# Will this change to a Trainium2 kernel pass its check?

The kernel runs 4 model parts in a row (aimv2, gmlpb, mamba370, rnnt) on the 8 cores of one Trainium2 chip. It is written with Tile and Bass and kept as a source tree under src/, which a build step joins into one file. The check builds it, runs it in the instruction-level simulator with the race detector on, and compares the outputs with a reference. The source before the change passes.

## The change

~~~diff
--- a/src/aimv2/down.py
+++ b/src/aimv2/down.py
@@ -1,18 +1,27 @@
 from src.common.dims import ABC, ALU, D
+from src.common.pe import Feed
 from src.common.section import finished
 TILES = 22
-def first_sums(k, n, bank, lo=0, hi=TILES, cols=slice(0, 512), late=(TILES, 0)):
+def first_pieces(k, n, bank, lo=0, hi=TILES, cols=slice(0, 512), late=(TILES, 0)):
     nc = k.nc
     for f in range(lo, hi):
         if f == late[0]:
             k.dve.hold(nc.tensor, late[1])
         k.stream.ready(nc.tensor, f"down{n}{f // 8}")
-        last = nc.tensor.matmul(bank[0:ABC, cols], k["hid"][:, f, 0:ABC], k[f"down{n}{f // 8}"][:, f % 8, cols], start=f == 0, stop=f == TILES - 1)
-    return k.pe(last)
+        last = nc.tensor.matmul(bank[0:ABC, cols], k["hid"][:, f, 0:ABC], k[f"down{n}{f // 8}"][:, f % 8, cols], start=f == lo, stop=f == hi - 1)
+        if f == hi - 1:
+            k.pe(last)
+        yield
+def first_sums(k, *args, **kwargs):
+    Feed(first_pieces(k, *args, **kwargs)).drain()
+    return k.pe.n
+def first_part(k, bank):
+    finished(k, ["x1_0", "x1p"], (k.dve, k.dve(k.nc.vector.tensor_tensor(k["x1p"][:], bank[0:ABC, :], k["x1_0"][:, 512:1024], ALU.add))))
 def first_out(k, n, bank, cols=slice(0, 512), count=None):
     k.pe.hold(k.nc.vector, count)
     place = slice(512 * n + cols.start, 512 * n + cols.stop)
-    c = k.dve(k.nc.vector.tensor_tensor(k["y0_0"][:, place], bank[0:ABC, cols], k["x1_0"][:, place], ALU.add))
+    x = k["x1p"][:, cols] if n else k["x1_0"][:, place]
+    c = k.dve(k.nc.vector.tensor_tensor(k["y0_0"][:, place], bank[0:ABC, cols], x, ALU.add))
     finished(k, "y0_0", (k.dve, c))
     return c
 def rest_sums(k, bank, lo, hi):
--- a/src/aimv2/plan.py
+++ b/src/aimv2/plan.py
@@ -39,6 +39,7 @@
     "hid": (W + 32768, [128, 22, OWN], BF16),
     "sg0": (W + 39808, [128, 3, OWN], BF16),
     "sg1": (W + 40768, [128, 3, OWN], BF16),
+    "x1p": (W + 39808, [ABC, 512], F32),
     "dth": (W + 15488, [128, 5, D], BF16),
     "dpart": (W + 55968, [128, 5, D], F32),
     "xo_0": (W + 59136, [ABC, DIM], BF16),
--- a/src/common/outputs.py
+++ b/src/common/outputs.py
@@ -24,17 +24,18 @@
             k.nc.sync.dma_start(out=to, in_=fro)
 def gather_early(k, after):
     with k.tc.issue_after(after.ins):
-        return gather(k, ("y1_all", 768, 512, _tokens(k["y1"], ABC)), ("y0_all", 768, 1024, _tokens(k["y0_0"], ABC)))
-def store_early(k, y1, y0):
+        return gather(k, ("y1_all", 768, 512, _tokens(k["y1"], ABC)))
+def store_early(k, y1):
     mark = k.nc.dram_tensor("mark", [1, 16], BF16)
     with k.tc.issue_after(k.nc.sync.dma_start(out=mark[:, :], in_=k["recv5_1"][0:1, 0, 0, 0:16]).ins):
         store(k, k.outs[1], y1[:])
-        store(k, k.outs[0][0:768, :], y0[:])
 def late(k):
+    y0, = gather(k, ("y0_all", 768, 1024, _tokens(k["y0_0"], ABC)))
+    store(k, k.outs[0][0:768, :], y0[:])
+    y2, = gather(k, ("y2_all", 512, 1024, _tokens(k["y2"], AB)))
+    store(k, k.outs[2], y2[:])
     rest, = gather(k, ("y0_rest", 512, 1024, _last(k["y0_1"])))
     store(k, k.outs[0][768:1280, :], rest[:])
-    y2, = gather(k, ("y2_all", 512, 1024, _tokens(k["y2"], AB)))
-    store(k, k.outs[2], y2[:])
     y3, = gather(k, ("y3_all", 480, 512, _halves(k["y3"])))
     store(k, k.outs[3], y3[:], by=None)
 
--- a/src/gmlpb/dense_out.py
+++ b/src/gmlpb/dense_out.py
@@ -1,4 +1,4 @@
-from src.aimv2.down import first_out, first_sums, release, rest_out, rest_sums
+from src.aimv2.down import first_part, release, rest_out, rest_sums
 from src.common.dims import ABC, ALU, LN_EXP
 from src.common.pe import Feed, warm
 from src.common.section import behind, finished, section
@@ -21,7 +21,7 @@
                     dve.hold(nc.tensor, dve(nc.vector.tensor_tensor(prod[half, tiles], k["recv3_1"][half].rearrange("p (j i) t -> p i j t", i=2)[:, i], u[half, tiles], ALU.mult)))
             if g == 0:
                 dve.hold(nc.sync)
-                k.stream.issue("down12")
+                k.stream.issue("rback0")
             for t in range(4 * g, 4 * g + 4):
                 mm = nc.tensor.matmul(k.bank[5][0:ABC, :], prod[:, t, :], k[f"wout{t // 6}"][:, t % 6, :], start=False, stop=t == 11)
         c = pe(mm)
@@ -31,19 +31,19 @@
         added = dve(nc.vector.tensor_tensor(y[:], k.bank[5][0:ABC, :], k["y0_0"][:, 0:512], ALU.add))
         finished(k, "y1", (dve, added))
         rest = Feed(rest_sums(k, k.bank[0], 0, 8))
-        rest.drain()
-        summed = pe.n
+        rest.take(2)
         sent = norm_in(k, added, k.bank[6])
         finished(k, "send4", (dve, sent))
         copied = turned(k, added, k.bank[1])
         finished(k, "y1T", (k.act, copied))
+        first_part(k, k.bank[7])
+        rest.drain()
+        summed = pe.n
         release(k, 0)
-        first = first_sums(k, 1, k.bank[7], 8)
-        first_out(k, 1, k.bank[7], count=first)
         last = warm(k, k.bank[4], 1, 64)
         k.pool(nc.gpsimd.memset(k["pre"][:, :, 0:4], 0.0))
         rest_out(k, k.bank[0], summed, "x1_1")
-        finished(k, ["bank0", "bank1", "bank5", "bank6", "bank7"], (pe, first), (dve, dve.n), (k.act, copied))
+        finished(k, ["bank0", "bank1", "bank5", "bank6", "bank7"], (pe, summed), (dve, dve.n), (k.act, copied))
         finished(k, "bank4", (pe, last))
         behind(k)
 
--- a/src/mamba370/plan.py
+++ b/src/mamba370/plan.py
@@ -3,8 +3,8 @@
 from src.common.dims import AB, BF16, CORES, F32
 from src.mamba370.config import DIM, T
 PLAN = {
-    "dtap": (W + 41728, [128, 16, 128], BF16),
-    "dskip": (W + 45824, [128, 2, 128], BF16),
+    "dtap": (W + 41856, [128, 16, 128], BF16),
+    "dskip": (W + 45952, [128, 2, 128], BF16),
     "hn": (W + 16896, [AB, 512], BF16),
     "mjunk": (W + 17920, [AB, 512], BF16),
     "send4": (W + 18944, [128, 4, AB], BF16),
--- a/src/mamba370/sequence.py
+++ b/src/mamba370/sequence.py
@@ -1,4 +1,4 @@
-from src.aimv2.down import release, rest_sums
+from src.aimv2.down import first_out, first_pieces
 from src.common.lanes import Steps
 from src.common.pe import Feed, warm
 from src.common.section import behind, finished, section
@@ -16,7 +16,7 @@
         p, mix, part = Project(k, s), Mix(k, s, bank[5:7]), Partial(k, s)
         in_order(k, s)
         s.need(nc.sync, "in4")
-        k.stream.issue("rin1")
+        k.stream.issue("rup0")
         rows = biases(k, k.io[0])
         p.dense("3", bank[1])
         steps.sizes(k, s, bank[7])
@@ -73,21 +73,27 @@
         link.values(k, s, bank[7])
         mix.near(2)
         mix.product(0)
+        s.need(nc.tensor, "behind")
+        tail = Feed(first_pieces(k, 1, bank[0], 8))
+        tail.take(2)
         mix.cut(3)
         mix.join(1)
         mix.far(2)
         mix.product(1)
+        tail.take(2)
         p.silu("z1")
         p.tanh("z0")
         mix.near(3)
         mix.join(2)
         mix.far(3)
         mix.product(2)
+        tail.take(3)
         p.silu("z0")
         mix.finish(0)
         part.square(0)
         for t in range(4):
             part.product(t, 0)
+        tail.take(3)
         mix.join(3)
         mix.product(3)
         mix.finish(1)
@@ -110,8 +116,8 @@
             finished(k, f"send5_{i}", *[s.at[f"O{t}"] for t in tiles], *([s.at["Q"]] if i == 1 else []))
         k.stream.release("mwo", *s.at["Y7"])
         behind(k)
-        s.need(nc.tensor, "behind", "O3")
-        Feed(rest_sums(k, bank[0], 8, 22)).drain()
-        release(k, 1, 2)
+        tail.drain()
+        first_out(k, 1, bank[0])
+        s.need(nc.tensor, "O3")
         warm(k, k.bank[7], 1)
 
--- a/src/rnnt/last.py
+++ b/src/rnnt/last.py
@@ -1,10 +1,10 @@
-from src.aimv2.down import rest_out
+from src.aimv2.down import release, rest_out, rest_sums
 from src.common.dims import LN_EXP, SIGMOID
-from src.common.pe import warm
+from src.common.pe import Feed, warm
 from src.common.section import behind, finished, section
 from src.mamba370 import own
 from src.rnnt import drive, loop, mlp
-LOADS = {0: "rup0", 2: "rup1", 4: "rdn0", 6: "rdn1"}
+LOADS = {0: "rup1", 1: "rdn0", 3: "rdn1"}
 def last(k):
     nc = k.nc
     with section(k, "last"):
@@ -21,7 +21,7 @@
         ready = own.add(k, scale, k.bank[2], summed, "y2T0")
         driven = drive.drive(k, ready)
         k.pool.hold(nc.vector, padded)
-        at = {}
+        at, rest = {}, Feed(rest_sums(k, k.bank[0], 8, 22))
         def between(i):
             if i in LOADS:
                 k.pe.hold(nc.sync)
@@ -30,6 +30,11 @@
                 at["rows"] = own.rows(k, at.get("second", ready), k.bank[2], f"y2T{i // 4}")
             if i in (1, 2):
                 at["sums"] = own.add_up(k, i + 1, k.bank[3])
+            if i:
+                rest.take(1)
+            if i == 7:
+                at["rest"] = k.pe.n
+                release(k, 1, 2)
             if i == 8:
                 mlp.early(k, k.dve.n)
             if i == 9:
@@ -37,8 +42,8 @@
         def after(i):
             if i in (0, 4):
                 own.rows_out(k, at["rows"], k.bank[2], i // 4)
-            if i == 1:
-                rest_out(k, k.bank[0], None, "y0_1")
+            if i == 7:
+                rest_out(k, k.bank[0], at["rest"], "y0_1")
             if i == 2:
                 at["second"] = own.add(k, scale, k.bank[3], at["sums"], "y2T1")
         end = loop.loop(k, driven, first_n, between, after)
--- a/src/schedule.py
+++ b/src/schedule.py
@@ -11,17 +11,18 @@
 from src.rnnt.last import last
 from src.rnnt import loads as rnnt_loads
 LOADS = [*gmlpb_loads.POSITION, *aimv2_loads.FIRST, *mamba_loads.W_IN, gmlpb_loads.W_OUT[0], *aimv2_loads.DOWN[0], *gmlpb_loads.W_IN,
-         gmlpb_loads.W_OUT[1], *aimv2_loads.DOWN[1], *mamba_loads.W_OUT, *rnnt_loads.GATES[2:], *rnnt_loads.GATES[:2], *rnnt_loads.DENSE]
+         gmlpb_loads.W_OUT[1], aimv2_loads.DOWN[1][0], *mamba_loads.W_OUT, rnnt_loads.GATES[2], *aimv2_loads.DOWN[1][1:], rnnt_loads.GATES[3],
+         *rnnt_loads.GATES[:2], *rnnt_loads.DENSE]
 SLOT = [*range(14), 1,
         0, 2, 3,
         14,
         4, 5, 6,
         7, 0, 2,
         8,
-        9, 10, 11,
-        13,
-        2, 12, 7, 14,
-        1, 8, 4, 5, 6]
+        9, 13, 2,
+        10, 11, 12,
+        7, 14,
+        1, 8, 0, 3, 4]
 def run(k):
     attention(k)
     turn = "R e S t -> S e R t"
~~~

## Review

The diff adds the tile x1p at W + 39808 in src/aimv2/plan.py, the same offset as sg0, and moves dtap and dskip by 128. Which tiles are placed near W + 39808 in that plan, and with what sizes?

~~~text
$ cat -n src/aimv2/plan.py | sed -n '1,75p'
1	from src.aimv2.config import DIM, T, TILES
2	from src.common.arena import CONST, EXTRA, RECV
3	from src.common.arena import WORK as W
4	from src.common.dims import ABC, BF16, D, F32, OWN
5	XN, PT = 4, 8
6	PLAN = {
7	    "hT": (W, [128, 8, T], BF16),
8	    "wqkv": (W + 20480, [128, 3, 8, 128], BF16),
9	    "qT": (W + 26624, [128, T], BF16),
10	    "kT": (W + 29184, [128, T], BF16),
11	    "v": (W + 31744, [128, 10, 132], BF16),
12	    "garows": (W + 34400, [128, 8], BF16),
13	    "ga": (W + 34400 + 256, [128, 8], F32),
14	    "stats1": (W + 34688, [128, 2, 16], F32),
15	    "junk": (W + 34816, [128, DIM], BF16),
16	    "squares": (W + 31744, [128, DIM], BF16),
17	    **{f"xn{i}": (W + 36864 + 2048 * i, [128, DIM], BF16) for i in range(XN)},
18	    **{f"xt{i}": (W + 45056 + 2048 * i, [128, DIM], BF16) for i in range(TILES)},
19	    **{f"pT{i}": (W + 38912 + 1024 * i, [128, 512], BF16) for i in range(PT)},
20	    "diag": (W + 47104, [128, 4, 128], BF16),
21	    "nmb0": (W + 48128, [128, 512], BF16),
22	    "nmb1": (W + 49152, [128, 512], BF16),
23	    "mixn": (W + 50176, [128, 4, 128], BF16),
24	    "send1a": (RECV + 14848, [128, 8, ABC], BF16),
25	    "send1b": (EXTRA + 6144, [128, 8, D], BF16),
26	    "mx": (CONST + 5216, [128, 10, 4], F32),
27	    "nm": (CONST + 5376, [128, 10], F32),
28	    "rinv": (CONST + 5440, [128, 12], F32),
29	    "recv1a": (RECV, [128, 8, ABC], BF16),
30	    "recv1b": (RECV + 1536, [128, 8, D], BF16),
31	    "x1_0": (W, [ABC, DIM], F32),
32	    "x1_1": (W + 4096, [128, 512], F32),
33	    "h2_0": (W + 6144, [ABC, DIM], BF16),
34	    "h2_1": (W + 8192, [128, 512], BF16),
35	    "h2T": (W + 9216, [128, 8, OWN], BF16),
36	    "y0_0": (W + 12352, [ABC, DIM], BF16),
37	    "y0_1": (W + 14400, [128, 512], BF16),
38	    "stats2": (W + 15424, [128, 16], F32),
39	    "hid": (W + 32768, [128, 22, OWN], BF16),
40	    "sg0": (W + 39808, [128, 3, OWN], BF16),
41	    "sg1": (W + 40768, [128, 3, OWN], BF16),
42	    "dth": (W + 15488, [128, 5, D], BF16),
43	    "dpart": (W + 55968, [128, 5, D], F32),
44	    "xo_0": (W + 59136, [ABC, DIM], BF16),
45	    "xo_1": (W + 61184, [128, 512], BF16),
46	    "gm_0": (W + 62208, [ABC, DIM], BF16),
47	    "gm_1": (W + 64256, [128, 512], BF16),
48	}
~~~

hid starts at W + 32768, sg0 at W + 39808 and sg1 at W + 40768; x1p is ABC rows of 512 F32, 2048 bytes, so it ends at W + 41856. dtap moves exactly there. From the dtap and dskip hunk: what lies in the mamba370 plan above dtap and dskip (4096 and 512 bytes, so up to W + 46464), and what between W + 32768 and W + 41856?

~~~text
$ cat -n src/mamba370/plan.py | sed -n '1,60p'
1	from src.common.arena import CONST, EXTRA, RECV
2	from src.common.arena import WORK as W
3	from src.common.dims import AB, BF16, CORES, F32
4	from src.mamba370.config import DIM, T
5	PLAN = {
6	    "dtap": (W + 41728, [128, 16, 128], BF16),
7	    "dskip": (W + 45824, [128, 2, 128], BF16),
8	    "hn": (W + 16896, [AB, 512], BF16),
9	    "mjunk": (W + 17920, [AB, 512], BF16),
10	    "send4": (W + 18944, [128, 4, AB], BF16),
11	    "mstats": (W + 64896, [128, 8], F32),
12	    "recv4": (RECV + 8704, [128, CORES, 4, AB], BF16),
13	    "mhT": (W + 20448, [128, 4, T], BF16),
14	    "pre": (W + 24544, [128, 4, 516], BF16),
15	    "u": (W + 28672, [128, 4, T], BF16),
16	    "zs": (W + 9728, [128, 2, T], BF16),
17	    **{n: (CONST + 2688 + 64 * i, [128, 4, 4], F32) for i, n in enumerate(("xb", "ab", "da", "runp"))},
18	    "parts": (CONST + 3744, [128, 4, 12], BF16),
19	    "runt": (CONST + 3840, [128, 4, 4], F32),
20	    "run3": (W + 47872, [12, T], BF16),
21	    "runc": (W + 51968, [128, 4, 4], F32),
22	    "dtc": (W + 52032, [128, 4, 4], F32),
23	    "vd": (W + 52096, [128, 4, 4, 64], BF16),
24	    "gt": (W + 54144, [128, 1280], BF16),
25	    "fd0": (W + 56704, [128, 1280], BF16),
26	    "fd1": (W + 16896, [128, 1280], BF16),
27	    "lt0": (W + 59264, [128, 1280], BF16),
28	    "lt1": (W + 61824, [128, 1280], BF16),
29	    "dg0": (W + 6144, [128, 4, 128], F32),
30	    "dg1": (W + 49920, [128, 4, 128], F32),
31	    "th0": (W, [128, T], BF16),
32	    "th1": (W + 1024, [128, T], BF16),
33	    "th2": (W + 2048, [128, T], BF16),
34	    "th3": (W + 3072, [128, T], BF16),
35	    "gated0": (EXTRA + 6144, [128, CORES, AB], BF16),
36	    "gated1": (EXTRA + 7168, [128, CORES, AB], BF16),
37	    "msq0": (W + 30720, [128, CORES, AB], BF16),
38	    "msq1": (W + 31744, [128, CORES, AB], BF16),
39	    "send5_0": (W + 24576, [128, CORES, 2, AB], BF16),
40	    "send5_1": (W + 26624, [128, CORES, 3, AB], BF16),
41	    "send5_2": (W, [128, CORES, 2, AB], BF16),
42	    "send5_3": (W + 2048, [128, CORES, 2, AB], BF16),
43	    "recv5_0": (RECV, [128, CORES, 2, AB], BF16),
44	    "recv5_1": (RECV + 2048, [128, CORES, 3, AB], BF16),
45	    "recv5_2": (RECV + 5120, [128, CORES, 2, AB], BF16),
46	    "recv5_3": (RECV + 12800, [128, CORES, 2, AB], BF16),
47	    "y2": (W + 22528, [AB, DIM], BF16),
48	    "y1T": (W + 19712, [128, 4, AB], BF16),
49	    "mrs": (W + 6144, [128, AB], F32),
50	    "mpart": (W + 6400, [128, 4, AB], F32),
51	    "y2T0": (W + 7424, [128, 4, AB], BF16),
52	    "y2T1": (W + 8192, [128, 4, AB], BF16),
53	}
~~~

Nothing in the mamba370 plan starts between W + 32768 and the old W + 41728; moved dskip would end at W + 46464, below run3 at W + 47872. x1p starts where hid ends if OWN is 160. From hid, x1p and y0_0, whose life the diff prolongs: which tiles of the other plans lie at W + 12352 to W + 15424 and W + 32768 to W + 46464, and what are OWN and ABC?

~~~text
$ grep -rnE '^(OWN|ABC|AB|A|B|C|D|W|WORK|RECV|EXTRA|CONST|T)\b.*=|"[^"]*": \((W( \+ (1[1-5]|2[89]|3[0-9]|4[0-9])[0-9]{3}.*)?,|W \+ (1[1-5]|2[89]|3[0-9]|4[0-9])[0-9]{3}|(STREAM|RING|EXTRA))' src
src/aimv2/config.py:2:T, DIM, SCALE = 1280, 1024, 0.088388348
src/aimv2/plan.py:7:    "hT": (W, [128, 8, T], BF16),
src/aimv2/plan.py:10:    "kT": (W + 29184, [128, T], BF16),
src/aimv2/plan.py:11:    "v": (W + 31744, [128, 10, 132], BF16),
src/aimv2/plan.py:12:    "garows": (W + 34400, [128, 8], BF16),
src/aimv2/plan.py:13:    "ga": (W + 34400 + 256, [128, 8], F32),
src/aimv2/plan.py:14:    "stats1": (W + 34688, [128, 2, 16], F32),
src/aimv2/plan.py:15:    "junk": (W + 34816, [128, DIM], BF16),
src/aimv2/plan.py:16:    "squares": (W + 31744, [128, DIM], BF16),
src/aimv2/plan.py:17:    **{f"xn{i}": (W + 36864 + 2048 * i, [128, DIM], BF16) for i in range(XN)},
src/aimv2/plan.py:18:    **{f"xt{i}": (W + 45056 + 2048 * i, [128, DIM], BF16) for i in range(TILES)},
src/aimv2/plan.py:19:    **{f"pT{i}": (W + 38912 + 1024 * i, [128, 512], BF16) for i in range(PT)},
src/aimv2/plan.py:20:    "diag": (W + 47104, [128, 4, 128], BF16),
src/aimv2/plan.py:21:    "nmb0": (W + 48128, [128, 512], BF16),
src/aimv2/plan.py:22:    "nmb1": (W + 49152, [128, 512], BF16),
src/aimv2/plan.py:25:    "send1b": (EXTRA + 6144, [128, 8, D], BF16),
src/aimv2/plan.py:31:    "x1_0": (W, [ABC, DIM], F32),
src/aimv2/plan.py:36:    "y0_0": (W + 12352, [ABC, DIM], BF16),
src/aimv2/plan.py:37:    "y0_1": (W + 14400, [128, 512], BF16),
src/aimv2/plan.py:38:    "stats2": (W + 15424, [128, 16], F32),
src/aimv2/plan.py:39:    "hid": (W + 32768, [128, 22, OWN], BF16),
src/aimv2/plan.py:40:    "sg0": (W + 39808, [128, 3, OWN], BF16),
src/aimv2/plan.py:41:    "sg1": (W + 40768, [128, 3, OWN], BF16),
src/aimv2/plan.py:42:    "dth": (W + 15488, [128, 5, D], BF16),
src/common/arena.py:5:CONST = 0
src/common/arena.py:6:RECV = 6 * KB
src/common/arena.py:7:WORK = 22 * KB
src/common/arena.py:11:EXTRA = RING + SLOT * SLOTS
src/common/dims.py:7:A, B, C, D = 60, 4, 32, 64
src/common/dims.py:8:AB, ABC, OWN = A + B, A + B + C, A + B + C + D
src/gmlpb/config.py:1:T, DIM, HALF, OURS = 768, 512, 1536, 192
src/gmlpb/plan.py:8:    "y1": (W + 15552, [ABC, DIM], BF16),
src/gmlpb/plan.py:10:    "goff": (W + 41728, [128, 2, T], F32),
src/gmlpb/plan.py:14:    "brow": (W + 47872, [128, HALF], BF16),
src/mamba370/config.py:1:T, DIM, INNER, HEADS, HEAD = 512, 1024, 2048, 4, 64
src/mamba370/plan.py:6:    "dtap": (W + 41728, [128, 16, 128], BF16),
src/mamba370/plan.py:7:    "dskip": (W + 45824, [128, 2, 128], BF16),
src/mamba370/plan.py:15:    "u": (W + 28672, [128, 4, T], BF16),
src/mamba370/plan.py:20:    "run3": (W + 47872, [12, T], BF16),
src/mamba370/plan.py:30:    "dg1": (W + 49920, [128, 4, 128], F32),
(48 lines in all)
~~~

OWN is 160, so hid is 7040 bytes and ends at W + 39808, not touching x1p. goff, however, is placed at W + 41728 with T = 768, 6144 bytes, so x1p (to W + 41856) shares its first 128 bytes. RNNT tiles did not appear in the printed lines. What does the rnnt plan put at hid, x1p, y0_0 and y0_1?

~~~text
$ cat -n src/rnnt/plan.py | sed -n '1,60p'
1	from src.common.arena import CONST
2	from src.common.arena import WORK as W
3	from src.common.dims import BF16, F32, SEQ
4	PLAN = {
5	    "rbias": (W + 44160, [128, 12], BF16),
6	    "h0T": (W + 44192, [128, 4, SEQ], BF16),
7	    **{n: (W + 44256 + 96 * i, [128, 4, SEQ], F32) for i, n in enumerate(("state0", "state1", "rg", "zg", "ng", "rn", "rn2", "gap", "part"))},
8	    "trC": (W + 53536, [128, 4, 64], BF16),
9	    "bmd": (CONST + 4672, [128, 256], BF16),
10	    "x3": (W + 54048, [128, 4, 64], F32),
11	    "rxb": (W + 55072, [128, 4, 64], BF16),
12	    "rhT": (W + 55584, [128, 4, 64], BF16),
13	    "rtmp": (W + 56096, [128, 4, 64], F32),
14	    "rhid": (W + 57120, [128, 16, 64], BF16),
15	    "y3": (W + 59168, [128, 256], BF16),
16	    "xlo": (W + 59680, [128, 4, 64], BF16),
17	    "xc": (W + 60192, [128, 4, 64], F32),
18	    "xg": (W + 61216, [128, 4, 64], F32),
19	    "xsq": (W + 62240, [128, 4, 64], BF16),
20	    "xrs": (W + 62752, [128, 64], F32),
21	}
~~~

The layout result leaves goff under x1p as the first open hazard. Where are goff, dtap, dskip, x1_0 and hid used or announced as finished or needed in src, and who reads goff?

~~~text
$ grep -rnE 'goff|dtap|dskip|"x1_0"|"hid"|"bank0"|"behind"|rback|"rin1|first_sums|first_out|store_early|gather_early|late\(k' src
src/aimv2/down.py:4:def first_sums(k, n, bank, lo=0, hi=TILES, cols=slice(0, 512), late=(TILES, 0)):
src/aimv2/down.py:10:        last = nc.tensor.matmul(bank[0:ABC, cols], k["hid"][:, f, 0:ABC], k[f"down{n}{f // 8}"][:, f % 8, cols], start=f == 0, stop=f == TILES - 1)
src/aimv2/down.py:12:def first_out(k, n, bank, cols=slice(0, 512), count=None):
src/aimv2/down.py:15:    c = k.dve(k.nc.vector.tensor_tensor(k["y0_0"][:, place], bank[0:ABC, cols], k["x1_0"][:, place], ALU.add))
src/aimv2/down.py:23:            last = nc.tensor.matmul(bank[D * n:D * n + D, :], k["hid"][:, f, ABC:ABC + D], k[f"down{n}{f // 8}"][:, f % 8, :], start=f == lo, stop=f == hi - 1)
src/aimv2/project.py:23:        k.dve.hold(nc.scalar, k.dve(nc.vector.tensor_tensor(k["x1_0"][:, cols], k.bank[n][0:ABC, :], k["xo_0"][:, cols], ALU.add)))
src/aimv2/project.py:24:        k.act(nc.scalar.activation(k["h2_0"][:, cols], k["x1_0"][:, cols], ACT.Square, scale=1 / 32, accum_out=st[0:ABC, n:n + 1]))
src/aimv2/project.py:51:            self.scaled.append(dve(nc.vector.scalar_tensor_tensor(k["h2_0"][:, cols], k["x1_0"][:, cols], st[0:ABC, 3:4], k["gm_0"][:, cols], ALU.mult, ALU.mult)))
src/aimv2/plan.py:31:    "x1_0": (W, [ABC, DIM], F32),
src/aimv2/plan.py:39:    "hid": (W + 32768, [128, 22, OWN], BF16),
src/aimv2/dense.py:2:from src.aimv2.down import first_out, first_sums
src/aimv2/dense.py:52:        counts = [first_sums(k, 0, bank, cols=cols, late=(gate_up.GROUPS[-1][0], ready[-1])) for bank, cols in pieces]
src/aimv2/dense.py:54:        ready = dense_in.norm_in(k, [(lambda i=i, p=p: first_out(k, 0, *p, counts[i]), p[1]) for i, p in enumerate(pieces)], k.bank[4])
src/aimv2/dense.py:80:        finished(k, ["bank0", "bank1"], turned, (k.pe, last))
src/aimv2/attention.py:99:        finished(k, "goff", *added[2:])
src/aimv2/gate_up.py:47:    return k.dve(nc.vector.scalar_tensor_tensor(k["hid"][:, f0:f0 + cnt, ABC:OWN], part, 0.5, view[1], ALU.mult, ALU.mult))
src/aimv2/gate_up.py:49:    nc, act, dve, hid = k.nc, k.act, k.dve, k["hid"]
src/schedule.py:36:    early = outputs.gather_early(k, arrived)
src/schedule.py:40:    outputs.store_early(k, *early)
src/schedule.py:42:    outputs.late(k)
src/common/outputs.py:25:def gather_early(k, after):
src/common/outputs.py:28:def store_early(k, y1, y0):
src/common/outputs.py:33:def late(k):
src/gmlpb/plan.py:10:    "goff": (W + 41728, [128, 2, T], F32),
src/gmlpb/dense_out.py:1:from src.aimv2.down import first_out, first_sums, release, rest_out, rest_sums
src/gmlpb/dense_out.py:41:        first = first_sums(k, 1, k.bank[7], 8)
src/gmlpb/dense_out.py:42:        first_out(k, 1, k.bank[7], count=first)
src/gmlpb/dense_out.py:46:        finished(k, ["bank0", "bank1", "bank5", "bank6", "bank7"], (pe, first), (dve, dve.n), (k.act, copied))
src/gmlpb/offset.py:29:    return lane, lane(copy(k["goff"][:, q, 384 * th:384 * th + 384], bank[:, 0:384]))
src/gmlpb/spatial.py:2:from src.aimv2.down import first_sums
src/gmlpb/spatial.py:23:                out, off = (t.rearrange("p (c t) -> p c t", c=4) for t in (ps[:, 0:384], k["goff"][:, q, 384 * th:384 * th + 384]))
src/gmlpb/spatial.py:34:        last = first_sums(k, 1, k.bank[7], 0, 8)
src/mamba370/mix.py:30:        s.need(k.nc.vector, f"X{h}", "diagonal", "behind", *([f"R{h - 2}"] if h > 1 else []))
src/mamba370/mix.py:35:        s.mark(f"K{f}", k.pe, k.nc.tensor.matmul(self.acc[f][:], k["dskip"][:, f, :], k["u"][:, f, :], start=True, stop=False, skip_group_check=True))
src/mamba370/link.py:21:    s.mark("behind", k.act, last)
src/mamba370/project.py:36:            last = k.nc.tensor.matmul(bank[:], k["dtap"][:, 4 * n + j, :], k["pre"][:, n, 1 + j:513 + j], start=j == 0, stop=j == 3)
src/mamba370/sequence.py:19:        k.stream.issue("rin1")
src/mamba370/sequence.py:64:        link.turn_values(k, s, bank[7], "behind")
src/mamba370/sequence.py:70:        p.dense("z0", bank[2], "behind")
src/mamba370/sequence.py:113:        s.need(nc.tensor, "behind", "O3")
(49 lines in all)
~~~

The rnnt plan starts at W + 44160 (rbias, h0T and the F32 states), so x1p and hid are clear of it but dtap, now up to W + 45952, lies over its first tiles as before. The grep for goff named gmlpb/spatial.py line 23 as its reader. From the sequence.py hunks: which banks does mamba use while tail holds bank[0]?

~~~text
$ cat -n src/mamba370/sequence.py | sed -n '1,80p'
1	from src.aimv2.down import release, rest_sums
2	from src.common.lanes import Steps
3	from src.common.pe import Feed, warm
4	from src.common.section import behind, finished, section
5	from src.mamba370 import link, steps
6	from src.mamba370.mix import Mix
7	from src.mamba370.partial import PIECES, Partial
8	from src.mamba370.project import Project, in_order
9	from src.rnnt.loads import biases
10	EXP = "exp_and_others"
11	def sequence(k):
12	    nc, bank = k.nc, k.bank
13	    act, dve = (nc.scalar, k.act), (nc.vector, k.dve)
14	    with section(k, "mamba_sequence"):
15	        s = Steps(k)
16	        p, mix, part = Project(k, s), Mix(k, s, bank[5:7]), Partial(k, s)
17	        in_order(k, s)
18	        s.need(nc.sync, "in4")
19	        k.stream.issue("rin1")
20	        rows = biases(k, k.io[0])
21	        p.dense("3", bank[1])
22	        steps.sizes(k, s, bank[7])
23	        p.evac("3", *dve)
24	        p.dense("2", bank[2])
25	        steps.logs(k, s, bank[7])
26	        nc.scalar.preload_act_table_set(EXP)
27	        p.dense("0", bank[0])
28	        p.evac("2", *dve)
29	        steps.softplus(k, s)
30	        steps.run(k, s, bank[7])
31	        p.dense("1", bank[1], "E3")
32	        p.evac("0", *act)
33	        steps.parts(k, s, bank[7])
34	        steps.rows(k, s, bank[7])
35	        p.evac("1", *act)
36	        p.conv("2", bank[3])
37	        steps.rows_out(k, s, bank[7])
38	        part.gain()
39	        p.conv("3", bank[4])
40	        p.tanh("2")
41	        mix.spread(0)
42	        p.silu("2")
43	        mix.spread(1)
44	        p.tanh("3")
45	        mix.cut(0)
46	        p.conv("1", bank[3], "U2")
47	        p.silu("3")
48	        mix.near(0)
49	        mix.cut(1)
50	        p.conv("0", bank[4], "U3")
51	        p.tanh("1")
52	        mix.near(1)
53	        link.links(k, s, [bank[2], bank[0], bank[7]])
54	        p.silu("1")
55	        p.tanh("0")
56	        p.dense("z1", bank[1], "E1")
57	        link.diagonal(k, s)
58	        mix.far(0)
59	        p.silu("0")
60	        link.behind(k, s)
61	        mix.acc = bank[3:5]
62	        mix.spread(2)
63	        mix.skip(0, "U1")
64	        link.turn_values(k, s, bank[7], "behind")
65	        mix.far(1)
66	        mix.cut(2)
67	        mix.join(0)
68	        mix.spread(3)
69	        mix.skip(1, "U0")
70	        p.dense("z0", bank[2], "behind")
71	        k.stream.release("wf", k.pe, k.pe.n)
72	        p.tanh("z1")
73	        link.values(k, s, bank[7])
74	        mix.near(2)
75	        mix.product(0)
76	        mix.cut(3)
77	        mix.join(1)
78	        mix.far(2)
79	        mix.product(1)
80	        p.silu("z1")
~~~

The tail of sequence.py holds the last hunk, where first_out moves to, and the plan put send5_2 and send5_3 over x1_0. Which tiles are written there, and what stands between behind(k) and the new first_out?

~~~text
$ cat -n src/mamba370/sequence.py | sed -n '81,120p'
81	        p.tanh("z0")
82	        mix.near(3)
83	        mix.join(2)
84	        mix.far(3)
85	        mix.product(2)
86	        p.silu("z0")
87	        mix.finish(0)
88	        part.square(0)
89	        for t in range(4):
90	            part.product(t, 0)
91	        mix.join(3)
92	        mix.product(3)
93	        mix.finish(1)
94	        part.square(1)
95	        for t in range(4):
96	            part.product(t, 1)
97	        part.out(0, *dve)
98	        part.out(1, *act)
99	        part.squares()
100	        part.out(2, *dve)
101	        part.out(3, *act)
102	        for t in range(4, 8):
103	            part.product(t, 0, 1)
104	            part.out(t, *(act if t % 2 else dve))
105	        finished(k, "pre", s.at["C0"])
106	        finished(k, "u", s.at["K1"])
107	        finished(k, [f"th{n}" for n in range(4)], s.at["Uz0"])
108	        finished(k, "bmd", (k.io[0], rows))
109	        for i, tiles in enumerate(PIECES):
110	            finished(k, f"send5_{i}", *[s.at[f"O{t}"] for t in tiles], *([s.at["Q"]] if i == 1 else []))
111	        k.stream.release("mwo", *s.at["Y7"])
112	        behind(k)
113	        s.need(nc.tensor, "behind", "O3")
114	        Feed(rest_sums(k, bank[0], 8, 22)).drain()
115	        release(k, 1, 2)
116	        warm(k, k.bank[7], 1)
~~~

tail starts on bank[0] after need behind only, and its take(3) pieces surround part.product of t 0 to 3; the old code needed O3 before its bank[0] matmuls (sequence.py lines 113 and 114). From that line: which banks does Partial write in product and squares, and is bank[0] among them?

~~~text
$ cat -n src/mamba370/partial.py | sed -n '1,60p'
1	from src.common.dims import ACT, ALU
2	from src.common.vectors import column
3	PIECES = ((0, 1), (2, 3), (4, 5), (6, 7))
4	BANKS = ((1, "Uz1"), (2, "Uz0"), (5, "X2"), (7, "vd"), (3, "F0"), (6, "X3"), (4, "F1"), (1, "O0"))
5	class Partial:
6	    def __init__(self, k, s):
7	        self.k, self.s = k, s
8	    def gain(self):
9	        k, nc = self.k, self.k.nc
10	        k.stream.ready(nc.vector, "mwo")
11	        for f in range(2):
12	            last = nc.vector.tensor_scalar(k["mwo"][:, f], k["mwo"][:, f], column(k, "mamba370_g_o", 2)[:, f:f + 1], None, ALU.mult)
13	        self.s.mark("wo", k.dve, last)
14	    def product(self, t, *features):
15	        k, s, nc = self.k, self.s, self.k.nc
16	        number, reader = BANKS[t]
17	        s.need(nc.tensor, "wo", reader)
18	        for f in features:
19	            s.need(nc.tensor, f"F{f}")
20	            last = nc.tensor.matmul(k.bank[number][:], k["mwo"][:, f, 128 * t:128 * t + 128], k[f"gated{f}"][:].rearrange("p c l -> p (c l)"), start=f == 0, stop=f == 1)
21	        s.mark(f"Y{t}", k.pe, last)
22	    def out(self, t, engine, lane):
23	        k, s = self.k, self.s
24	        s.need(engine, f"Y{t}")
25	        copy = engine.copy if engine is k.nc.scalar else engine.tensor_copy
26	        s.mark(f"O{t}", lane, copy(k[f"send5_{t // 2}"][:, :, t % 2, :], k.bank[BANKS[t][0]][:].rearrange("p (c l) -> p c l", c=8)))
27	    def square(self, f):
28	        k, s = self.k, self.s
29	        s.need(k.nc.scalar, f"F{f}", "L3")
30	        s.mark(f"Q{f}", k.act, k.nc.scalar.activation(k[f"msq{f}"][:], k[f"gated{f}"][:], ACT.Square))
31	    def squares(self):
32	        k, s = self.k, self.s
33	        s.need(k.nc.vector, "Q0", "Q1")
34	        s.mark("Q", k.dve, k.nc.vector.tensor_tensor(k["send5_1"][:, :, 2, :], k["msq0"][:], k["msq1"][:], ALU.add))
~~~

BANKS in partial.py line 4 holds 1, 2, 5, 7, 3, 6, 4, 1, so Partial never writes bank[0]. Open: the last reader of bank[0] in link.links, rest_sums after first_out, and the ring slots. From the schedule.py hunk (LOADS and SLOT): which loads stand in these lists in which order, and where is each slot's tile released?

~~~text
$ grep -rnE '^(POSITION|FIRST|W_IN|W_OUT|DOWN|GATES|DENSE|UP|GATE_UP)\b|stream\.(release|issue)\(|def release|for n in range\(2\) for|Load\(|^    \("|"r(in|back|up|dn)|"rback' src
src/aimv2/down.py:28:def release(k, *pieces):
src/aimv2/down.py:31:            k.stream.release(f"down{n}{j}", k.pe, k.pe.n)
src/aimv2/project.py:27:                k.stream.release(f"wo{j}", k.pe, c)
src/aimv2/plan.py:28:    "rinv": (CONST + 5440, [128, 12], F32),
src/aimv2/dense.py:17:        k.stream.issue("gu5")
src/aimv2/dense.py:23:        k.stream.issue("wpg")
src/aimv2/dense.py:41:                k.stream.issue(ISSUE[g])
src/aimv2/dense.py:55:        k.stream.issue("wout1")
src/aimv2/attention.py:43:        k.stream.issue("gate4")
src/aimv2/loads.py:10:FIRST = [(f"wo{j}", [128, 4, 1024], _cols("aimv2_w_o", 0, 1024, 512 * j, 512 * j + 512)) for j in range(2)]
src/aimv2/loads.py:13:FIRST += [("gu5", [128, 2, 8, 256], _two(2560, 256))]
src/aimv2/loads.py:14:DOWN = [[(f"down{n}{j}", [128, 8, 512], _down(n, j, cnt)) for j, cnt in enumerate((8, 8, 6))] for n in range(2)]
src/aimv2/attend.py:52:            k.dve(nc.vector.reciprocal(k["rinv"][:, 4 * b + 2 * h:4 * b + 2 * h + 2], k.bank[SUMS[h]][:].rearrange("p (t f) -> p t f", t=2)[:, :, 128]))
src/aimv2/attend.py:57:            last = nc.vector.tensor_scalar(k["mixn"][:, t, :], src, k["rinv"][:, 4 * b + t:4 * b + t + 1], None, ALU.mult)
src/aimv2/gate_up.py:8:FIRST, LAST, ALL = (0, ABC), (ABC, D), (0, OWN)
src/aimv2/gate_up.py:28:                k.stream.release(f"{m}{f // 4}", k.pe, k.pe.n)
src/aimv2/gate_up.py:30:                k.stream.release("gu5", k.pe, k.pe.n)
src/common/stream.py:38:    def release(self, name, lane, count, last=True):
src/common/vectors.py:5:FIRST = {"gmlpb_g_a0": 0, "gmlpb_b_a0": 4, "mamba370_g_a": 8, "mamba370_g_o": 16, "taps": 18, "rnnt_g_m": 34, "rnnt_b_m": 38, "rnnt_b_mup": 42, "rnnt_b_in": 58, "rnnt_b_o": 70}
src/gmlpb/dense_in.py:61:        k.stream.release(f"win{j}", pe, pe.n)
src/gmlpb/dense_out.py:24:                k.stream.issue("down12")
src/gmlpb/dense_out.py:29:            k.stream.release(f"wout{h}", pe, c)
src/gmlpb/offset.py:18:        k.stream.release(f"wp{h}", k.pool, c)
src/gmlpb/loads.py:23:POSITION = [(f"wp{h}", [ABC, 4, T], _w_pos(h)) for h in range(2)]
src/gmlpb/loads.py:24:W_IN = [(f"win{j}", [128, 4, 1024], _w_in(j)) for j in (1, 2, 0)]
src/gmlpb/loads.py:25:W_OUT = [(f"wout{h}", [128, 6, DIM], _w_out(h)) for h in range(2)]
src/gmlpb/position.py:14:            k.stream.release(name, k.pool, c)
src/gmlpb/spatial.py:21:                        k.stream.issue("down10")
src/mamba370/sequence.py:19:        k.stream.issue("rin1")
src/mamba370/sequence.py:71:        k.stream.release("wf", k.pe, k.pe.n)
src/mamba370/sequence.py:111:        k.stream.release("mwo", *s.at["Y7"])
src/mamba370/weights.py:19:    k.stream.release(name, dve, dve(last), last=part > 0)
src/mamba370/loads.py:11:W_IN = [("wzv", [128, 2, 8, 256], _zv), ("wpg", [128, 8, 260], _pg), ("wf", [128, 4, 772], None)]
src/mamba370/loads.py:12:W_OUT = [("mwo", [128, 2, 1024], _out)]
src/rnnt/drive.py:4:GATES = (("r", 0, 4), ("n", 2, 5), ("z", 1, 6))
src/rnnt/drive.py:15:    k.stream.ready(nc.tensor, "rin0", "rin1")
src/rnnt/drive.py:22:                last = mm(k, out[:, t], k[f"rin{kt // 2}"][:, kt % 2, gate, 128 * t:128 * t + 128], xT[:, kt, 0:A], False, kt == 3)
src/rnnt/drive.py:25:        k.stream.release(f"rin{h}", pe, pe.n)
src/rnnt/last.py:7:LOADS = {0: "rup0", 2: "rup1", 4: "rdn0", 6: "rdn1"}
src/rnnt/last.py:28:                k.stream.issue(LOADS[i])
(53 lines in all)
~~~

The grep gave DOWN as down00 to down12, W_IN as wzv, wpg, wf, and releases of down pieces on the PE counter at down.py line 31. In the diff's SLOT, slots 0, 3 and 4 replace 4, 5 and 6 for the last loads. From stream.issue and stream.release: how does an issue order a load behind its slot's release, and what does ready wait on when issue order changes?

~~~text
$ cat -n src/common/stream.py | sed -n '1,60p'
1	from src.common.arena import RING, SLOT, SLOTS
2	from src.common.lanes import Lane
3	from src.common.section import finished
4	class Stream:
5	    def __init__(self, k, loads, slots):
6	        self.k, self.loads, self.next = k, loads, 0
7	        self.lane = [Lane(k.tc, f"slot{s}") for s in range(SLOTS + 1)]
8	        self.slot = {load[0]: s for load, s in zip(loads, slots, strict=True)}
9	        self.holder, self.freed = {}, set()
10	        self.credit, self.arrival = {}, {}
11	        k.lanes += self.lane
12	        k.loose |= set(self.lane)
13	    def restart(self):
14	        self.credit, self.arrival = {}, {}
15	    def take(self, engine):
16	        name, shape, _ = self.loads[self.next]
17	        s = self.slot[name]
18	        old = self.holder.get(s)
19	        assert old is None or old in self.freed, f"{name} would overwrite {old}, which is still in use"
20	        for lane, count in self.credit.pop(s, ()):
21	            lane.hold(engine, count)
22	        self.holder[s] = name
23	        self.next += 1
24	        return self.k.place(name, RING + SLOT * s, shape)
25	    def issue(self, upto):
26	        k = self.k
27	        while upto not in self.holder.values() or self.holder[self.slot[upto]] != upto:
28	            name, _, parts = self.loads[self.next]
29	            t, lane = self.take(k.nc.sync), self.lane[self.slot[name]]
30	            for where, src in parts(k):
31	                lane.dma(k.nc.sync.dma_start(out=t[where], in_=src))
32	            self.arrival[name] = lane.n
33	            finished(k, name, (lane, lane.n))
34	    def ready(self, engine, *names):
35	        for name in names:
36	            if name in self.arrival:
37	                self.lane[self.slot[name]].hold(engine, self.arrival[name])
38	    def release(self, name, lane, count, last=True):
39	        s = self.slot[name]
40	        arrived = [(self.lane[s], self.arrival[name])] if name in self.arrival else []
41	        finished(self.k, name, *arrived, (lane, count))
42	        if last:
43	            self.credit[s] = ((lane, count),)
44	            self.freed.add(name)
~~~

Asked of src/rnnt and its last.py from the last.py hunk, since rest_sums now holds bank[0] across loop steps 1 to 7: which banks do the rnnt files write or read?

~~~text
$ grep -rnE 'bank\[|bank[0-9]|^(GATES|DENSE)|^ +\(?f?"r(in|up|dn|back|out)|DENSE|def (early|up|down)|between\(|after\(|stream\.' src/rnnt
src/rnnt/drive.py:4:GATES = (("r", 0, 4), ("n", 2, 5), ("z", 1, 6))
src/rnnt/drive.py:6:    return k.bank[bank][:, 0:4 * A].rearrange("p (t a) -> p t a", t=4)
src/rnnt/drive.py:15:    k.stream.ready(nc.tensor, "rin0", "rin1")
src/rnnt/drive.py:25:        k.stream.release(f"rin{h}", pe, pe.n)
src/rnnt/last.py:13:        state = loop.first(k, k.bank[5])
src/rnnt/last.py:17:        own.add_up(k, 0, k.bank[2])
src/rnnt/last.py:18:        scale = own.scale(k, k.bank[3])
src/rnnt/last.py:19:        summed = own.add_up(k, 1, k.bank[2])
src/rnnt/last.py:21:        ready = own.add(k, scale, k.bank[2], summed, "y2T0")
src/rnnt/last.py:25:        def between(i):
src/rnnt/last.py:28:                k.stream.issue(LOADS[i])
src/rnnt/last.py:30:                at["rows"] = own.rows(k, at.get("second", ready), k.bank[2], f"y2T{i // 4}")
src/rnnt/last.py:32:                at["sums"] = own.add_up(k, i + 1, k.bank[3])
src/rnnt/last.py:36:                warm(k, k.bank[3], 2)
src/rnnt/last.py:37:        def after(i):
src/rnnt/last.py:39:                own.rows_out(k, at["rows"], k.bank[2], i // 4)
src/rnnt/last.py:41:                rest_out(k, k.bank[0], None, "y0_1")
src/rnnt/last.py:43:                at["second"] = own.add(k, scale, k.bank[3], at["sums"], "y2T1")
src/rnnt/loop.py:8:        return k.bank[N][:, 0:4 * SEQ].rearrange("p (t b) -> p t b", t=4)
src/rnnt/loop.py:24:def early(k, ready):
src/rnnt/loop.py:26:    k.stream.ready(k.nc.tensor, "rback0", "rback1")
src/rnnt/loop.py:57:        between(i)
src/rnnt/loop.py:58:        after(i)
src/rnnt/loop.py:60:        k.stream.release(f"rback{h}", pe, pe.n)
src/rnnt/mlp.py:7:    return k.bank[7][:, 0:256].rearrange("p (j t) -> p j t", j=4)
src/rnnt/mlp.py:13:def early(k, ready):
src/rnnt/mlp.py:15:    k.stream.ready(k.nc.tensor, "rwo")
src/rnnt/mlp.py:22:    warm(k, k.bank[3], 1)
src/rnnt/mlp.py:28:        last = nc.tensor.matmul(k.bank[1][:, 0:64], k["ones"][:], k["rxb"][:, j, :], start=j == 0, stop=j == 3)
src/rnnt/mlp.py:30:    warm(k, k.bank[3], 3)
src/rnnt/mlp.py:33:    c = dve(nc.vector.scalar_tensor_tensor(k["xc"][:], wide(k.bank[1][:, 0:64]), -1 / DIM, k["x3"][:], ALU.mult, ALU.add))
src/rnnt/mlp.py:42:        last = nc.tensor.matmul(k.bank[0][:, 0:64], k["ones"][:], k["xsq"][:, j, :], start=j == 0, stop=j == 3)
src/rnnt/mlp.py:44:    act.hold(nc.vector, rstd(k, k["xrs"][:], k.bank[0][:, 0:64], [(pe, c)], 1 / DIM))
src/rnnt/mlp.py:49:    warm(k, k.bank[3], 2)
src/rnnt/mlp.py:57:def up(k, ready):
src/rnnt/mlp.py:59:    k.stream.ready(nc.tensor, "rup0", "rup1", "rdn0", "rdn1")
src/rnnt/mlp.py:62:        bank = k.bank[2 + g]
src/rnnt/mlp.py:67:                last = nc.tensor.matmul(bank[:, 64 * i:64 * i + 64], k[f"rup{f // 8}"][:, kt, 128 * (f % 8):128 * (f % 8) + 128], k["rhT"][:, kt], start=kt == 0, stop=kt == 3)
src/rnnt/mlp.py:73:            dve(nc.vector.tensor_tensor(k["rtmp"][:], bank[:, 0:256].rearrange("p (i t) -> p i t", i=4), bias[:, 4 * g:4 * g + 4].unsqueeze(2).to_broadcast([128, 4, 64]), ALU.add))
src/rnnt/mlp.py:79:                last = nc.scalar.activation(out[:, i], bank[:, 64 * i:64 * i + 64], ACT.Relu, bias=bias[:, 4 * g + i:4 * g + i + 1])
(50 lines in all)
~~~

stream.take asserts that the old slot holder is freed and holds its credit; among the forty lines printed, rnnt names bank[0] in mlp.py lines 42 and 44 and in last.py line 41, the rest_out. Open from the diff: whether the take(1) calls in last.py finish rest_sums 8 to 22, and who reads bank[0] after link.links. Where does rest_sums yield?

~~~text
$ grep -rnE '^ +yield|if f % |def (take|drain|rest_sums|rest_out|links|behind|diagonal|far|join|product|first_pieces)|for f in range\(lo|for n in range\(2\):$|next\(|banks|k\.bank\[0\]|mark\("(behind|diagonal)|(read|last|ps|out|b|bank|src)\b.*, bank\b.*in (zip|enumerate)' src
src/aimv2/down.py:6:    for f in range(lo, hi):
src/aimv2/down.py:18:def rest_sums(k, bank, lo, hi):
src/aimv2/down.py:20:    for f in range(lo, hi):
src/aimv2/down.py:21:        for n in range(2):
src/aimv2/down.py:26:        if f % 2:
src/aimv2/down.py:27:            yield
src/aimv2/down.py:30:        for n in range(2):
src/aimv2/down.py:32:def rest_out(k, bank, count, name):
src/aimv2/norm.py:39:    def drain(self, i):
src/aimv2/project.py:12:            for n in range(2):
src/aimv2/project.py:40:        for n in range(2):
src/aimv2/project.py:49:        for n in range(2):
src/aimv2/project.py:53:    def turn(self, banks):
src/aimv2/project.py:57:            view, c = flip(k, banks[n], k["h2_0"][:, 512 * n:512 * n + 512], ABC, 4)
src/aimv2/dense.py:29:        gate_up.ahead(k, 0, (k.bank[0], k.bank[1]))
src/aimv2/dense.py:36:        def behind(g):
src/aimv2/dense.py:51:        pieces = [(k.bank[0], slice(0, 384)), (k.bank[4], slice(384, 512))]
src/aimv2/dense.py:67:        banks = [k.bank[b] for b in (3, 6, 7)]
src/aimv2/dense.py:69:        counts = dense_in.first_half(k, banks)
src/aimv2/dense.py:73:        dense_in.gelu_first(k, counts, banks)
src/aimv2/attention.py:92:        banks = k.bank[4:8]
src/aimv2/attention.py:93:        counts = [offset.product(k, i, bank) for i, bank in enumerate(banks)]
src/aimv2/attention.py:95:        added = [offset.product_out(k, i, bank, counts[i], *engines[i % 2]) for i, bank in enumerate(banks)]
src/aimv2/attention.py:98:        warm(k, k.bank[0], 4)
src/aimv2/scores.py:5:    def __init__(self, k, s, banks):
src/aimv2/scores.py:6:        self.k, self.s, self.banks, self.turn, self.bank = k, s, banks, 0, {}
src/aimv2/scores.py:7:    def take(self, name, reader):
src/aimv2/scores.py:8:        b = self.bank[name] = self.banks[self.turn % 2]
src/aimv2/loads.py:27:    for n in range(2):
src/aimv2/attend.py:35:    def product(self, b, g):
src/aimv2/qkv.py:43:    return f"E{w}{next(c for c, (c0, n) in CHUNKS.items() if c0 <= 128 * tile < c0 + n)}"
src/aimv2/gate_up.py:50:    banks = Ring([(k.bank[2 * i], k.bank[2 * i + 1]) for i in range(2)])
src/aimv2/gate_up.py:55:        pair = banks.take(nc.tensor)
src/aimv2/gate_up.py:67:        banks.give((act, c), (dve, sg_read[g]))
src/common/section.py:9:        yield
src/common/section.py:25:def behind(k):
src/common/stream.py:15:    def take(self, engine):
src/common/lanes.py:21:    def take(self, *engines):
src/common/lanes.py:39:    def take(self, engine, buffer, reader):
src/common/vectors.py:48:def turn(k, banks):
(77 lines in all)
~~~

rest_sums loops f in range(lo, hi) and yields after odd f (down.py lines 20, 26, 27): 8 to 21 gives seven yields, matching take(1) at i = 1 to 7. The printed forty lines did not show link's and mix's bank uses or Feed.take, so these stay open and are weighed. Question left for the check: do the early use of bank[0] and the new x1p hold?

## Verdict

1. The change moves the n = 1 sums 8 to 21 into mamba on bank[0], saves the first eight as x1p, and moves the rest_sums of 8 to 22 into last; those of 0 to 8 stay in dense_out.py.
2. Memory: hid ends at W + 32768 + 7040 = W + 39808. x1p takes 2048 bytes, to W + 41856, where dtap now starts; dskip ends at W + 46464, below run3 at W + 47872. The printed rnnt WORK tiles start at W + 44160. th0 to th3, send5_2 and send5_3 overlay x1_0, but first_out for n = 1 now reads x1p. goff (W + 41728) shares 128 bytes with x1p; spatial.py reads it earlier, so an order is likely, not proved.
3. Ring: rwo, rup0, rup1, rdn0, rdn1 are likely in slots 1, 8, 0, 3, 4, whose former holders include wf (released at sequence.py line 71) and down00 (release(k, 0)). stream.py lines 19 to 21 assert release and hold the credit.
4. Sums: rest_sums yields seven times.
5. Weightiest: bank[0] loses the wait for O3. BANKS in partial.py line 4 omits bank 0; link.links uses banks 2, 0 and 7, and bank 2 is reused at line 70 after "behind" alone. The last reader in link was not read: open, but likely covered.
6. Overwriting bank[0] in last after first_out is likely ordered through the Vector counts the loop waits on; open, weighed low. The kernel likely passes.

Forecast: passes.

## The check

~~~text
tile_stack_aimv2_gmlpb_mamba370_rnnt.py: 52 modules, 2207 lines
Relative error of output 0 in the simulator: 3.362e-03
Relative error of output 1 in the simulator: 5.265e-03
Relative error of output 2 in the simulator: 7.131e-03
Relative error of output 3 in the simulator: 8.382e-03
1 passed
~~~

## What the pass rests on

The changed kernel passed with all four outputs within 9e-03. The last grep put behind in src/common/section.py line 25, beside finished. From first_part's finished(k, ["x1_0", "x1p"], ...): what does finished do to a tile?

~~~text
$ cat -n src/common/section.py | sed -n '1,50p'
1	from contextlib import contextmanager
2	@contextmanager
3	def section(k, name):
4	    for lane in k.lanes:
5	        lane.restart()
6	    k.stream.restart()
7	    k.used, k.early, done = {}, {}, {}
8	    with k.tc.tile_critical(name=name, done=done):
9	        yield
10	        ends = [(lane, lane.n) for lane in k.lanes if lane.n and lane not in k.loose]
11	        for tensor_name, tensor in k.used.items():
12	            for lane, count in k.early.get(tensor_name, ends):
13	                done.setdefault((lane.sem, count), []).append(tensor[:])
14	        for lane in k.lanes:
15	            if lane.n:
16	                done.setdefault((lane.sem, lane.n), [])
17	    k.used = None
18	def finished(k, names, *at):
19	    last = {}
20	    for lane, count in at:
21	        last[lane] = max(count, last.get(lane, 0))
22	    at = tuple(last.items())
23	    for n in [names] if isinstance(names, str) else names:
24	        k.early[n] = at
25	def behind(k):
26	    t = k["scrap"]
27	    k.dve(k.nc.vector.memset(t[0:1, 0:1], 0.0))
28	    k.act(k.nc.scalar.copy(t[32:33, 0:1], k["eps"][32:33, :]))
29	    if k.pool.n:
30	        k.pool.hold(k.nc.gpsimd)
31	        k.pool(k.nc.gpsimd.memset(t[64:65, 0:1], 0.0))
~~~

The changed down.py is now in src/. From the hunk for first_out: what is its exact line that chooses between x1p and x1_0, and where does rest_sums increment the PE lane?

~~~text
$ cat -n src/aimv2/down.py | sed -n '1,48p'
1	from src.common.dims import ABC, ALU, D
2	from src.common.pe import Feed
3	from src.common.section import finished
4	TILES = 22
5	def first_pieces(k, n, bank, lo=0, hi=TILES, cols=slice(0, 512), late=(TILES, 0)):
6	    nc = k.nc
7	    for f in range(lo, hi):
8	        if f == late[0]:
9	            k.dve.hold(nc.tensor, late[1])
10	        k.stream.ready(nc.tensor, f"down{n}{f // 8}")
11	        last = nc.tensor.matmul(bank[0:ABC, cols], k["hid"][:, f, 0:ABC], k[f"down{n}{f // 8}"][:, f % 8, cols], start=f == lo, stop=f == hi - 1)
12	        if f == hi - 1:
13	            k.pe(last)
14	        yield
15	def first_sums(k, *args, **kwargs):
16	    Feed(first_pieces(k, *args, **kwargs)).drain()
17	    return k.pe.n
18	def first_part(k, bank):
19	    finished(k, ["x1_0", "x1p"], (k.dve, k.dve(k.nc.vector.tensor_tensor(k["x1p"][:], bank[0:ABC, :], k["x1_0"][:, 512:1024], ALU.add))))
20	def first_out(k, n, bank, cols=slice(0, 512), count=None):
21	    k.pe.hold(k.nc.vector, count)
22	    place = slice(512 * n + cols.start, 512 * n + cols.stop)
23	    x = k["x1p"][:, cols] if n else k["x1_0"][:, place]
24	    c = k.dve(k.nc.vector.tensor_tensor(k["y0_0"][:, place], bank[0:ABC, cols], x, ALU.add))
25	    finished(k, "y0_0", (k.dve, c))
26	    return c
27	def rest_sums(k, bank, lo, hi):
28	    nc = k.nc
29	    for f in range(lo, hi):
30	        for n in range(2):
31	            k.stream.ready(nc.tensor, f"down{n}{f // 8}")
32	            last = nc.tensor.matmul(bank[D * n:D * n + D, :], k["hid"][:, f, ABC:ABC + D], k[f"down{n}{f // 8}"][:, f % 8, :], start=f == lo, stop=f == hi - 1)
33	        if f == hi - 1:
34	            k.pe(last)
35	        if f % 2:
36	            yield
37	def release(k, *pieces):
38	    for j in pieces:
39	        for n in range(2):
40	            k.stream.release(f"down{n}{j}", k.pe, k.pe.n)
41	def rest_out(k, bank, count, name):
42	    k.pe.hold(k.nc.vector, count)
43	    finished(k, name, (k.dve, k.dve(k.nc.vector.tensor_tensor(k[name][:], bank[:], k["x1_1"][:], ALU.add))))
~~~

Which lines of src/common define place and __getitem__?

~~~text
$ grep -rnE 'def |finished|done|release|overlap|assert|tiles\[|bounds' src/common/arena.py
13:    def __init__(self, nc):
18:    def place(self, name, offset, shape, dtype=BF16):
~~~

finished records the counts at which a section hands a tile on. down.py line 21 is the wait of Vector for the PE lane in first_out, and line 13 increments that lane after the last piece. The grep in arena.py printed only __init__ and place, so it did not settle how names resolve. What does the run report when line 21 holds for n = 0 alone?

down.py line 21 makes Vector wait for the PE lane before first_out reads the sums of n = 1 in bank[0]. In mamba_sequence, tail.drain() issues the last four matmuls after the products Y0 to Y7, while Vector's last wait for PE that the read lines show is that of out(6) for Y6. Line 23 picks x1p, written by Vector itself, and the instruction on line 24 reads it together with bank[0]. Without the wait nothing in the lines read orders this read after the final matmuls on Tensor; the kernel should fail with a data race on bank[0].

~~~diff
--- a/src/aimv2/down.py
+++ b/src/aimv2/down.py
@@ -18,7 +18,8 @@
 def first_part(k, bank):
     finished(k, ["x1_0", "x1p"], (k.dve, k.dve(k.nc.vector.tensor_tensor(k["x1p"][:], bank[0:ABC, :], k["x1_0"][:, 512:1024], ALU.add))))
 def first_out(k, n, bank, cols=slice(0, 512), count=None):
-    k.pe.hold(k.nc.vector, count)
+    if n == 0:
+        k.pe.hold(k.nc.vector, count)
     place = slice(512 * n + cols.start, 512 * n + cols.stop)
     x = k["x1p"][:, cols] if n else k["x1_0"][:, place]
     c = k.dve(k.nc.vector.tensor_tensor(k["y0_0"][:, place], bank[0:ABC, cols], x, ALU.add))
~~~

Data race: the detector should raise RaceCondition in the run, between the Vector tensor_tensor of down.py that reads bank[0] in first_out and a Tensor matmul of first_pieces that writes bank[0] in mamba_sequence. The build should go through.

~~~text
tile_stack_aimv2_gmlpb_mamba370_rnnt.py: 52 modules, 2208 lines
E   concourse.bass_interp.WorkerRaceCondition: Worker process crashed during simulation: 1 (exit code 1), 2 (exit code 1), 3 (exit code 1), 4 (exit code 1), 5 (exit code 1), 6 (exit code 1), 7 (exit code 1), 8 (exit code 1)
E   Worker 1 raised bass_rust.PsumBankConflict: PSUM bank conflict (core 0): DVE READ(bank0) and the earlier PE WRITE(bank0) both use PSUM bank 0, partitions 0-31, and nothing orders them: the earlier instruction is PE instruction #1593 and engine DVE is only synchronized with PE instructions through #1587. Two engines may not access one 2048-byte PSUM bank within the same 32-partition quadrant at the same time, reads included and whether or not their bytes overlap (here partitions 0-95 on PE and 0-95 on DVE): the bank is one single-ported RAM per partition and the hardware does not arbitrate. On trn2 the NEFF runs to completion and NRT reports TRAINIUM_NC_ERROR_TYPE_PSUM_COLLISION (NRT_EXEC_COMPLETED_WITH_ERR, code 1004), a colliding read can return corrupted data and a colliding Activation or DVE write is mostly dropped; measured for every pairing of a PE write, an Activation read or write and a DVE read or write in one block, clean across quadrants and across banks. Order the two with a semaphore wait, or put them on different banks. (neuron-cc's scheduler fences such pairs, in a 
E   Prior Instruction I-3526 :  PE Matmult out=[dt.float32@bank0_set:[[512, 96], [1, 512]]] in=[dt.bfloat16@timed_kernel/down12_3143_set+2560:[[4096, 128], [1, 512]], dt.bfloat16@timed_kernel/hid_1520_set+3360:[[3520, 128], [1, 96]]] start_tensor_calc=False stop_tensor_calc=True tile_size=(128, 128) tile_position=(0, 0)  update:S[pe]++1 layer=timed_kernel
E   Current Instruction I-3527 : DVE TensorTensor out=[dt.bfloat16@timed_kernel/y0_0_2097_set+512:[[1024, 96], [1, 512]]] in=[dt.float32@bank0_set:[[512, 96], [1, 512]], dt.float32@timed_kernel/x1p_2689_set:[[512, 96], [1, 512]]] op=AluOpType.add  update:S[dve]++1 layer=timed_kernel
E   Prior WRITE AP: PhysicalAccessPattern(ap=[[512, 96], [1, 512]], offset=0, dtype=dt.float32, dynamic_ap_info=None, memref='bank0', memsetref='bank0_set', shape_register=None, bass_ap=None)
E   Current READ AP: PhysicalAccessPattern(ap=[[512, 96], [1, 512]], offset=0, dtype=dt.float32, dynamic_ap_info=None, memref='bank0', memsetref='bank0_set', shape_register=None, bass_ap=None)
E   Prior Instruction Traceback:
E     File "test_sim_stack_aimv2_gmlpb_mamba370_rnnt.py", line 1161, in test_tile_stack_aimv2_gmlpb_mamba370_rnnt
E       _rtest()
E     File "test_sim_stack_aimv2_gmlpb_mamba370_rnnt.py", line 867, in test_tile_stack_aimv2_gmlpb_mamba370_rnnt
E       _ret = tile_stack_aimv2_gmlpb_mamba370_rnnt_kernel(tc, ins, outs)
E     File "src/main.py:28, in tile_stack_aimv2_gmlpb_mamba370_rnnt_kernel
E       schedule__run(k)
E     File "src/schedule.py:38, in schedule__run
E       mamba370_sequence__sequence(k)
E     File "src/mamba370/sequence.py:119, in mamba370_sequence__sequence
E       tail.drain()
E     File "src/common/pe.py:35, in drain
E       while self.take():
E     File "src/common/pe.py:27, in take
E       next(self.queue[0])
E     File "src/aimv2/down.py:11, in aimv2_down__first_pieces
E       last = nc.tensor.matmul(bank[0:common_dims__ABC, cols], k["hid"][:, f, 0:common_dims__ABC], k[f"down{n}{f // 8}"][:, f % 8, cols], start=f == lo, stop=f == hi - 1)
E   Current Instruction Traceback:
E     File "test_sim_stack_aimv2_gmlpb_mamba370_rnnt.py", line 1161, in test_tile_stack_aimv2_gmlpb_mamba370_rnnt
E       _rtest()
E     File "test_sim_stack_aimv2_gmlpb_mamba370_rnnt.py", line 867, in test_tile_stack_aimv2_gmlpb_mamba370_rnnt
E       _ret = tile_stack_aimv2_gmlpb_mamba370_rnnt_kernel(tc, ins, outs)
E     File "src/main.py:28, in tile_stack_aimv2_gmlpb_mamba370_rnnt_kernel
E       schedule__run(k)
E     File "src/schedule.py:38, in schedule__run
E       mamba370_sequence__sequence(k)
E     File "src/mamba370/sequence.py:120, in mamba370_sequence__sequence
E       aimv2_down__first_out(k, 1, bank[0])
E     File "src/aimv2/down.py:25, in aimv2_down__first_out
E       c = k.dve(k.nc.vector.tensor_tensor(k["y0_0"][:, place], bank[0:common_dims__ABC, cols], x, common_dims__ALU.add))
E   (The other workers' errors are in this exception's `raised`, and on stderr.)
1 failed
~~~

## Why

In src/aimv2/down.py, first_part stores in x1p the second half of x1_0 plus the sums of pieces 0 to 7. In mamba_sequence Tensor sums pieces 8 to 21 in bank[0]; first_out holds Vector on the PE lane, then adds bank[0] and x1p. The changed kernel passed with that hold. With the hold limited to n = 0, worker 1 raised PsumBankConflict: DVE was synchronized with PE through instruction 1587, while the last matmul on bank 0 was 1593. The forecast for that run named RaceCondition. The runs do not isolate the placement of x1p, the ring slots or the start on bank[0] before O3. Here first_out's read of the n = 1 sums held with Vector waiting for the last matmul's PE count, and failed without that wait.

Read before the verdict: src/aimv2/plan.py:1-75, src/mamba370/plan.py:1-60, src/rnnt/plan.py:1-60, src/mamba370/sequence.py:1-80, src/mamba370/sequence.py:81-120, src/mamba370/partial.py:1-60, src/common/stream.py:1-60.
